# Will this change to a Trainium2 kernel pass its check?

The kernel runs 3 model parts in a row (qwen306, citri, f5) on the 8 cores of one Trainium2 chip. It is written with Tile and Bass and kept as a source tree under src/, which a build step joins into one file. The check builds it, runs it in the instruction-level simulator with the race detector on, and compares the outputs with a reference. The source before the change passes.

## The change

~~~diff
--- a/src/qwen306/attn.py
+++ b/src/qwen306/attn.py
@@ -14,11 +14,13 @@
     top = stat[:, N_MAX + h : N_MAX + h + 1]
     softmax.row_max(nc, top, ps[:, :end])
     nc.vector.tensor_scalar(k.sb("q.diag", j % 2)[:, h, :], k.consts.ident[:], top, None, ALU.mult)
+def next_bank(k):
+    k.turn_st += 1
+    return B_ST[k.turn_st % len(B_ST)]
 def weigh(k, j, g):
     nc, qkt, pt = k.nc, k.sb("q.qkt"), k.sb("q.pt", j % 2)
     n = min(2, j + 1 - g)
-    ps = k.bank(B_ST[(k.turn_st) % len(B_ST)], [P, n, HEADS, P], F32, "st")
-    k.turn_st += 1
+    ps = k.bank(next_bank(k), [P, n, HEADS, P], F32, "st")
     for i in range(n):
         key = g + i
         nc.tensor.matmul(ps[:, i], lhsT=qkt[:, 2, key * P : (key + 1) * P], rhs=qkt[:, 0:2, j * P : (j + 1) * P], start=True, stop=False)
--- a/src/qwen306/boot.py
+++ b/src/qwen306/boot.py
@@ -12,11 +12,12 @@
     for n, _, _ in WEIGHTS:
         w = k.sb(f"q.w{n}")
         burst(k, f"w{n}", [(w, w[:], k.ins[f"qwen306_w_{n}"][:, :].rearrange("(p k) c -> p k c", k=KT))])
+def load_gains(k):
+    rows = k.sb("q.rows")
+    burst(k, "gains", [(rows, rows[:, at : at + size], k.ins[f"qwen306_{n}"][:].unsqueeze(0)) for n, at, size in GAINS], k.nc.scalar)
 def load_tables(k):
-    raw, rows = k.sb("q.raw"), k.sb("q.rows")
-    moves = [(rows, rows[:, at : at + size], k.ins[f"qwen306_{n}"][:].unsqueeze(0)) for n, at, size in GAINS]
-    moves += [(raw, raw[:, i, :, :], k.ins[f"qwen306_{n}"][:, :].rearrange("(p r) c -> p r c", p=P)) for i, n in enumerate(("cos", "sin"))]
-    burst(k, "tables", moves)
+    raw = k.sb("q.raw")
+    burst(k, "tables", [(raw, raw[:, i, :, :], k.ins[f"qwen306_{n}"][:, :].rearrange("(p r) c -> p r c", p=P)) for i, n in enumerate(("cos", "sin"))])
 def load_own(k, pid):
     nc, x, own = k.nc, k.ins["qwen306_x"], k.sb("q.own")
     nc.sync.dma_start(own[:LEN_B, :], x[bass.ds(pid * LEN_B + FIRST_B, LEN_B), :])
--- a/src/qwen306/pipeline.py
+++ b/src/qwen306/pipeline.py
@@ -2,49 +2,53 @@
 from src.common.types import ENG
 from src.qwen306 import attn, boot, proj, qkv
 from src.qwen306.config import B_EARLY, B_GRAM, B_QKV, B_TURN, B_XT, HEADS, TILES
-AHEAD = 4
+AHEAD = 3
 def prologue(k):
     warm.hold(k, B_TURN, 6)
+    qkv.turn_x(k, 0, B_XT[0])
+    qkv.row_scale(k, 0, B_GRAM)
+    warm.hold(k, B_TURN, 8)
+    boot.spread_gains(k)
+    boot.fold_gain(k)
+    qkv.scale_rows(k, 0, qkv.project(k, 0, B_EARLY[0]))
+    qkv.turn_x(k, 1, B_XT[1])
+    qkv.row_scale(k, 1, B_GRAM)
+    boot.turn_rows(k)
+    ps = qkv.project(k, 1, B_EARLY[2])
+    boot.turn_columns(k)
+    qkv.scale_rows(k, 1, ps)
+    qkv.turn_x(k, 2, B_XT[2])
+    qkv.row_scale(k, 2, B_GRAM)
+    qkv.turn_x(k, 3, B_XT[0])
+    qkv.scale_rows(k, 2, qkv.project(k, 2, B_EARLY[0]))
+    qkv.row_scale(k, 3, B_GRAM)
+    qkv.turn_x(k, 4, B_XT[1])
     for j in range(2):
-        qkv.turn_x(k, j, B_XT[j])
-        qkv.row_scale(k, j, B_GRAM)
-    boot.spread_gains(k)
-    boot.turn_rows(k)
-    boot.fold_gain(k)
-    for j in range(AHEAD):
-        ps = qkv.project(k, j, B_EARLY[0])
-        if j == 0:
-            boot.turn_columns(k)
-        qkv.scale_rows(k, j, ps)
-        qkv.turn_x(k, j + 2, B_XT[j % 3])
-        if j + 2 <= AHEAD:
-            qkv.row_scale(k, j + 2, B_GRAM)
-        if j >= 2:
-            qkv.rope(k, j - 2)
-            qkv.turn_qk(k, j - 2)
+        qkv.rope(k, j)
+        qkv.turn_qk(k, j)
     for h in range(HEADS):
         attn.scores(k, 0, h)
 def step(k, j):
-    ahead = j + 1 < TILES
-    if ahead:
+    groups = list(range(0, j + 1, 2))
+    if j + 1 < TILES:
         attn.scores(k, j + 1, 0)
-    if j + 2 < TILES:
-        qkv.rope(k, j + 2)
-    groups = list(range(0, j + 1, 2))
     for g in groups[:2]:
         attn.weigh(k, j, g)
-    if ahead:
+    if j + 1 < TILES:
         attn.scores(k, j + 1, 1)
     for g in groups[2:]:
         attn.weigh(k, j, g)
+    if j:
+        attn.turn_mix(k, j - 1)
+    ps = qkv.project(k, j + AHEAD, B_QKV) if j + AHEAD < TILES else None
     if j + 2 < TILES:
+        qkv.rope(k, j + 2)
         qkv.turn_qk(k, j + 2)
+    if ps:
+        qkv.scale_rows(k, j + AHEAD, ps)
     attn.mix(k, j)
-    if j + AHEAD < TILES:
-        qkv.scale_rows(k, j + AHEAD, qkv.project(k, j + AHEAD, B_QKV))
-    attn.turn_mix(k, j)
     if j + AHEAD + 1 < TILES:
-        qkv.row_scale(k, j + AHEAD + 1, B_QKV)
+        qkv.row_scale(k, j + AHEAD + 1, attn.next_bank(k))
     if j + AHEAD + 2 < TILES:
         qkv.turn_x(k, j + AHEAD + 2, B_TURN)
 def run(k):
@@ -55,7 +59,7 @@
     with k.tc.manual_schedule(engines={ENG.PE, ENG.Activation, ENG.DVE}):
         for j in range(TILES):
             step(k, j)
-            if j == 2:
+            if j == 3:
                 proj.send_early(k, x)
     proj.send_late(k, x)
     warm.hold(k, B_QKV, 14)
--- a/src/schedule.py
+++ b/src/schedule.py
@@ -62,10 +62,11 @@
     with k.tc.manual_schedule(engines={ENG.SP, ENG.Pool, ENG.DVE}):
         warm.start(k)
         k.consts = consts.Consts(k)
+        q_boot.load_gains(k)
         q_boot.load_x(k, range(1))
+        q_boot.load_weights(k)
+        q_boot.load_x(k, range(1, 2))
         q_boot.load_tables(k)
-        q_boot.load_x(k, range(1, 2))
-        q_boot.load_weights(k)
         q_boot.load_x(k, range(2, q_config.TILES))
         for j in range(q_config.TILES):
             k.nc.gpsimd.memset(k.sb("q.qkv", j)[:, 512:513], 1.0)
~~~

## Review

No result precedes this look. The diff moves the calls of mix and turn_mix of src/qwen306/attn.py within step and adds next_bank. Which banks and tiles do scores, weigh, mix and turn_mix in attn.py use, and which engines write them?

~~~text
$ cat -n src/qwen306/attn.py | sed -n '1,60p'
1	from src.common import softmax
2	from src.common.types import ACT, ALU, F32, P
3	from src.qwen306.config import B_PV, B_S, B_ST, B_TURN, HEAD, HEADS
4	N_MAX, N_INV = 8, 10
5	def scores(k, j, h):
6	    nc, qkt, stat, end = k.nc, k.sb("q.qkt"), k.sb("q.stat", j), (j + 1) * P
7	    one = end <= 512
8	    ps = k.bank(B_S + h if one else B_S, [P, 512 if one else 1024], F32, "s")
9	    query = qkt[:, h, j * P : end]
10	    for c in range(0, end, 512):
11	        e = min(end, c + 512)
12	        nc.tensor.matmul(ps[:, c:e], lhsT=query, rhs=qkt[:, 2, c:e], start=True, stop=e < end)
13	    nc.tensor.matmul(ps[:, j * P : end], lhsT=k.consts.ident[:], rhs=k.consts.causal[:], start=False, stop=True)
14	    top = stat[:, N_MAX + h : N_MAX + h + 1]
15	    softmax.row_max(nc, top, ps[:, :end])
16	    nc.vector.tensor_scalar(k.sb("q.diag", j % 2)[:, h, :], k.consts.ident[:], top, None, ALU.mult)
17	def weigh(k, j, g):
18	    nc, qkt, pt = k.nc, k.sb("q.qkt"), k.sb("q.pt", j % 2)
19	    n = min(2, j + 1 - g)
20	    ps = k.bank(B_ST[(k.turn_st) % len(B_ST)], [P, n, HEADS, P], F32, "st")
21	    k.turn_st += 1
22	    for i in range(n):
23	        key = g + i
24	        nc.tensor.matmul(ps[:, i], lhsT=qkt[:, 2, key * P : (key + 1) * P], rhs=qkt[:, 0:2, j * P : (j + 1) * P], start=True, stop=False)
25	        if key == j:
26	            nc.tensor.matmul(ps[:, i], lhsT=k.consts.ident[:], rhs=k.consts.causal_t[:], start=False, stop=False)
27	        nc.tensor.matmul(ps[:, i], lhsT=k.consts.ones[:], rhs=k.sb("q.diag", j % 2)[:], start=False, stop=True)
28	    nc.scalar.activation(pt[:, g : g + n], ps[:], ACT.Exp)
29	def mix(k, j):
30	    nc, pt, stat, out = k.nc, k.sb("q.pt", j % 2), k.sb("q.stat", j), k.sb("q.mixrow", j % 2)
31	    ps = k.bank(B_PV, [P, HEADS, HEAD + 1], F32, "pv")
32	    for h in range(HEADS):
33	        for i in range(j + 1):
34	            nc.tensor.matmul(ps[:, h, :], lhsT=pt[:, i, h, :], rhs=k.sb("q.qkv", i)[:, 384:513], start=i == 0, stop=i == j)
35	    inv = stat[:, N_INV : N_INV + HEADS]
36	    nc.vector.reciprocal(inv, ps[:, :, HEAD])
37	    for h in range(HEADS):
38	        nc.scalar.activation(out[:, h, :], ps[:, h, :HEAD], ACT.Copy, scale=inv[:, h : h + 1])
39	def turn_mix(k, j):
40	    nc, row = k.nc, k.sb("q.mixrow", j % 2)
41	    ps = k.bank(B_TURN, [P, HEADS, P], k.sb("q.mixrow").dtype, "mixt")
42	    for h in range(HEADS):
43	        nc.tensor.transpose(ps[:, h, :], row[:, h, :], k.consts.ident[:])
44	    nc.vector.tensor_copy(k.sb("q.mix")[:, :, j * P : (j + 1) * P], ps[:])
~~~

attn.py lines 17-44 answer for three of them: weigh uses B_ST banks, mix B_PV, turn_mix B_TURN; turn_mix transposes q.mixrow j % 2 and line 44 copies columns of tile j into q.mix. The changed step calls turn_mix for j - 1 only. What does src/qwen306/pipeline.py do after the loop over TILES, where the last tile would need its turn?

~~~text
$ cat -n src/qwen306/pipeline.py | sed -n '1,70p'
1	from src.common import warm
2	from src.common.types import ENG
3	from src.qwen306 import attn, boot, proj, qkv
4	from src.qwen306.config import B_EARLY, B_GRAM, B_QKV, B_TURN, B_XT, HEADS, TILES
5	AHEAD = 4
6	def prologue(k):
7	    warm.hold(k, B_TURN, 6)
8	    for j in range(2):
9	        qkv.turn_x(k, j, B_XT[j])
10	        qkv.row_scale(k, j, B_GRAM)
11	    boot.spread_gains(k)
12	    boot.turn_rows(k)
13	    boot.fold_gain(k)
14	    for j in range(AHEAD):
15	        ps = qkv.project(k, j, B_EARLY[0])
16	        if j == 0:
17	            boot.turn_columns(k)
18	        qkv.scale_rows(k, j, ps)
19	        qkv.turn_x(k, j + 2, B_XT[j % 3])
20	        if j + 2 <= AHEAD:
21	            qkv.row_scale(k, j + 2, B_GRAM)
22	        if j >= 2:
23	            qkv.rope(k, j - 2)
24	            qkv.turn_qk(k, j - 2)
25	    for h in range(HEADS):
26	        attn.scores(k, 0, h)
27	def step(k, j):
28	    ahead = j + 1 < TILES
29	    if ahead:
30	        attn.scores(k, j + 1, 0)
31	    if j + 2 < TILES:
32	        qkv.rope(k, j + 2)
33	    groups = list(range(0, j + 1, 2))
34	    for g in groups[:2]:
35	        attn.weigh(k, j, g)
36	    if ahead:
37	        attn.scores(k, j + 1, 1)
38	    for g in groups[2:]:
39	        attn.weigh(k, j, g)
40	    if j + 2 < TILES:
41	        qkv.turn_qk(k, j + 2)
42	    attn.mix(k, j)
43	    if j + AHEAD < TILES:
44	        qkv.scale_rows(k, j + AHEAD, qkv.project(k, j + AHEAD, B_QKV))
45	    attn.turn_mix(k, j)
46	    if j + AHEAD + 1 < TILES:
47	        qkv.row_scale(k, j + AHEAD + 1, B_QKV)
48	    if j + AHEAD + 2 < TILES:
49	        qkv.turn_x(k, j + AHEAD + 2, B_TURN)
50	def run(k):
51	    k.turn_st = 0
52	    with k.tc.manual_schedule(engines={ENG.PE, ENG.Activation, ENG.DVE, ENG.Pool}):
53	        prologue(k)
54	    x = proj.open_exchange(k)
55	    with k.tc.manual_schedule(engines={ENG.PE, ENG.Activation, ENG.DVE}):
56	        for j in range(TILES):
57	            step(k, j)
58	            if j == 2:
59	                proj.send_early(k, x)
60	    proj.send_late(k, x)
61	    warm.hold(k, B_QKV, 14)
62	    x.close()
~~~

pipeline.py lines 56-62 show send_early inside the loop, send_late and warm.hold after it, and no turn_mix after the loop in that file. Does src/qwen306/proj.py, imported at line 3, turn the last tile, and which columns of q.mix do send_early (moved by the diff from j 2 to j 3) and send_late read?

~~~text
$ cat -n src/qwen306/proj.py | sed -n '1,60p'
1	from src.common.exchange import Exchange
2	from src.common.matmul import accumulate, flip
3	from src.common.norms import inv_sqrt, mean_square
4	from src.common.types import ALU, F32, P
5	from src.qwen306.config import B_H2, B_PROJ, EPS, FIRST_B, KT, LEN_B, WIDTH
6	WORD = "R p h (S t) -> S p (R h) t"
7	def open_exchange(k):
8	    every = k.sb("q.mixall")
9	    return Exchange(k, "mix", [every[:, :, LEN_B:], every[:, :, :LEN_B]])
10	def send_early(k, x):
11	    x.send(k.sb("q.mix")[:, :, :FIRST_B], scatter=WORD)
12	def send_late(k, x):
13	    x.send(k.sb("q.mix")[:, :, FIRST_B:], scatter=WORD)
14	def project(k):
15	    nc, every, x1 = k.nc, k.sb("q.mixall"), k.sb("q.x1")
16	    ps = k.bank(B_PROJ, [P, WIDTH], F32, "wo")
17	    for n in range(2):
18	        col = slice(512 * n, 512 * n + 512)
19	        accumulate(nc, ps[:, col], [(every[:, c, :], k.stream.take(f"q.wo{c // 4}")[:, c % 4, col]) for c in range(16)])
20	        nc.vector.tensor_tensor(x1[:, col], ps[:, col], k.sb("q.own")[:, col], ALU.add)
21	    for i in range(4):
22	        k.stream.done(f"q.wo{i}")
23	def norm(k):
24	    nc, x1, h2, stat = k.nc, k.sb("q.x1"), k.sb("q.h2"), k.sb("q.stat2")
25	    mean_square(nc, stat[:, 0:1], x1[:], WIDTH, k.sb("q.waste")[:])
26	    inv_sqrt(k, stat[:, 1:2], stat[:, 0:1], EPS)
27	    nc.vector.tensor_scalar(h2[:], x1[:], stat[:, 1:2], None, ALU.mult)
28	    ps = flip(k, B_H2, [h2[:, i * P : (i + 1) * P] for i in range(KT)], P, "h2t")
29	    for i in range(KT):
30	        nc.vector.tensor_scalar(k.sb("q.h2t")[:, i, :], ps[:, i, :], k.vec.col("qwen306_g_m", i), None, ALU.mult)
~~~

The same reading of pipeline.py lines 56-62 left the last tile open, since no turn_mix stands after the loop in that file and the changed step turns j - 1 only. At which lines of src/ is turn_mix called, and where are q.mix, q.mixrow, turn_st and the B_ names of the diff defined or used?

~~~text
$ grep -rnE 'turn_mix|q\.mix|turn_st|AHEAD|B_(EARLY|GRAM|QKV|TURN|XT|ST|S|PV)\b' src
src/citri/config.py:6:B_XT, B_U, B_HT, B_HID, B_Y, B_SE = 7, (0, 1), 2, (3, 4, 0, 1), 5, 6
src/citri/out.py:1:from src.citri.config import B_XT, KT, OWN
src/citri/out.py:19:    ps = flip(k, B_XT, [k.sb("c.out")[:, t, :] for t in range(KT)], OWN, "y1")
src/citri/entry.py:2:from src.citri.config import B_XT, B_Y, HALO, KT, OWN, TAPS, name
src/citri/entry.py:29:    ps = flip(k, B_XT, [y0[:OWN, i * P : (i + 1) * P] for i in range(KT)], P, "cxt")
src/qwen306/boot.py:5:from src.qwen306.config import B_EARLY, FIRST_B, HEAD, KT, LEN_A, LEN_B, SCALE, TILES
src/qwen306/boot.py:26:    ps = k.bank(B_EARLY[1], [P, 512], F32, "gains")
src/qwen306/boot.py:45:    ps = k.bank(B_EARLY[2], [P, 8, P], BF16, "trig")
src/qwen306/boot.py:52:    ps = k.bank(B_EARLY[1], [P, TILES, P], BF16, "trig2")
src/qwen306/proj.py:8:    every = k.sb("q.mixall")
src/qwen306/proj.py:11:    x.send(k.sb("q.mix")[:, :, :FIRST_B], scatter=WORD)
src/qwen306/proj.py:13:    x.send(k.sb("q.mix")[:, :, FIRST_B:], scatter=WORD)
src/qwen306/proj.py:15:    nc, every, x1 = k.nc, k.sb("q.mixall"), k.sb("q.x1")
src/qwen306/config.py:9:B_S, B_ST, B_PV, B_QKV, B_TURN = 0, (2, 3, 4), 5, 6, 7
src/qwen306/config.py:10:B_XT, B_EARLY, B_GRAM = (2, 3, 4), (6, 0, 1), 5
src/qwen306/attn.py:3:from src.qwen306.config import B_PV, B_S, B_ST, B_TURN, HEAD, HEADS
src/qwen306/attn.py:8:    ps = k.bank(B_S + h if one else B_S, [P, 512 if one else 1024], F32, "s")
src/qwen306/attn.py:20:    ps = k.bank(B_ST[(k.turn_st) % len(B_ST)], [P, n, HEADS, P], F32, "st")
src/qwen306/attn.py:21:    k.turn_st += 1
src/qwen306/attn.py:30:    nc, pt, stat, out = k.nc, k.sb("q.pt", j % 2), k.sb("q.stat", j), k.sb("q.mixrow", j % 2)
src/qwen306/attn.py:31:    ps = k.bank(B_PV, [P, HEADS, HEAD + 1], F32, "pv")
src/qwen306/attn.py:39:def turn_mix(k, j):
src/qwen306/attn.py:40:    nc, row = k.nc, k.sb("q.mixrow", j % 2)
src/qwen306/attn.py:41:    ps = k.bank(B_TURN, [P, HEADS, P], k.sb("q.mixrow").dtype, "mixt")
src/qwen306/attn.py:44:    nc.vector.tensor_copy(k.sb("q.mix")[:, :, j * P : (j + 1) * P], ps[:])
src/qwen306/plan.py:25:    p.add("q.mixrow", [P, HEADS, HEAD], BF16, b, z, copies=2)
src/qwen306/plan.py:26:    p.add("q.mix", [P, HEADS, TOKENS], BF16, b, z)
src/qwen306/plan.py:27:    p.add("q.mixall", [P, 16, P], BF16, b, "q_proj")
src/qwen306/qkv.py:4:from src.qwen306.config import B_TURN, EPS, HEAD, KT, WIDTH
src/qwen306/qkv.py:43:    ps = flip(k, B_TURN, [out[:, h * HEAD : (h + 1) * HEAD] for h in range(3)], P, "qkt")
src/qwen306/pipeline.py:4:from src.qwen306.config import B_EARLY, B_GRAM, B_QKV, B_TURN, B_XT, HEADS, TILES
src/qwen306/pipeline.py:5:AHEAD = 4
src/qwen306/pipeline.py:7:    warm.hold(k, B_TURN, 6)
src/qwen306/pipeline.py:9:        qkv.turn_x(k, j, B_XT[j])
src/qwen306/pipeline.py:10:        qkv.row_scale(k, j, B_GRAM)
src/qwen306/pipeline.py:14:    for j in range(AHEAD):
src/qwen306/pipeline.py:15:        ps = qkv.project(k, j, B_EARLY[0])
src/qwen306/pipeline.py:19:        qkv.turn_x(k, j + 2, B_XT[j % 3])
src/qwen306/pipeline.py:20:        if j + 2 <= AHEAD:
src/qwen306/pipeline.py:21:            qkv.row_scale(k, j + 2, B_GRAM)
(56 lines in all)
~~~

proj.py lines 10-13 split q.mix at FIRST_B and call no turn_mix; the grep printed 40 of 56 hits, with the rest cut off. In src/qwen306/config.py, what are TILES and FIRST_B, so that the tile whose turn_mix is absent and the columns of each send can be placed?

~~~text
$ cat -n src/qwen306/config.py | sed -n '1,40p'
1	NAME = "qwen306"
2	TOKENS, WIDTH, HIDDEN = 1024, 1024, 3072
3	HEADS, HEAD = 2, 128
4	TILES, KT = TOKENS // 128, WIDTH // 128
5	FIRST_B, LEN_B, LEN_A = 384, 80, 48
6	SCALE, EPS = 0.088388348, 1e-6
7	COLS = ("core_a", "core_b", "hbm")
8	SHARDS = {"qwen306_w_q": (None, COLS), "qwen306_w_k": (None, COLS), "qwen306_w_v": (None, COLS)}
9	B_S, B_ST, B_PV, B_QKV, B_TURN = 0, (2, 3, 4), 5, 6, 7
10	B_XT, B_EARLY, B_GRAM = (2, 3, 4), (6, 0, 1), 5
11	B_PROJ, B_H2, B_GATE, B_UP, B_HID, B_DOWN = 6, 4, (0, 2), (1, 3), (4, 5), 6
12	VECTORS = [("qwen306_g_m", 8)]
~~~

The grep pointed to src/qwen306/plan.py lines 25-26, where q.mixrow has two copies and q.mix spans TOKENS columns. What lifetimes and copies does plan.py give those tiles and the q.raw, q.rows, q.qkv and x tiles that the diff loads or reorders?

~~~text
$ cat -n src/qwen306/plan.py | sed -n '1,50p'
1	from src.common.stream import Load
2	from src.common.types import BF16, F32, P
3	from src.qwen306.config import HEAD, HEADS, KT, TILES, TOKENS, WIDTH
4	def buffers(p):
5	    a, b, z = "q_boot", "q_attn", "q_attn"
6	    p.add("q.x", [P, WIDTH], BF16, a, z, copies=TILES)
7	    p.add("q.xt", [P, KT, P], BF16, a, z, copies=TILES)
8	    p.add("q.wqkv", [P, KT, 512], BF16, a, z)
9	    for n, cols in (("q", 256), ("k", 128), ("v", 128)):
10	        p.add(f"q.w{n}", [P, KT, cols], BF16, a)
11	    p.add("q.rows", [1, 1280], BF16, a)
12	    p.add("q.ga", [P, KT], F32, a)
13	    p.add("q.raw", [P, 2, 8, 64], BF16, a)
14	    p.add("q.flat", [P, TOKENS], BF16, a)
15	    p.add("q.trig", [P, TILES, 2, 64], BF16, a, z)
16	    p.add("q.gain", [P, 3, HEAD], BF16, a, z)
17	    p.add("q.stat", [P, 16], F32, a, z, copies=TILES)
18	    p.add("q.waste", [P, WIDTH], BF16, a, "q_proj")
19	    p.add("q.qkv", [P, 528], BF16, a, z, copies=TILES)
20	    p.add("q.rope", [P, 3, 384], BF16, a, z, copies=2)
21	    p.add("q.roped", [P, 384], BF16, a, z, copies=2)
22	    p.add("q.qkt", [P, 3, TOKENS], BF16, b, z)
23	    p.add("q.diag", [P, HEADS, P], BF16, b, z, copies=2)
24	    p.add("q.pt", [P, TILES, HEADS, P], BF16, b, z, copies=2)
25	    p.add("q.mixrow", [P, HEADS, HEAD], BF16, b, z, copies=2)
26	    p.add("q.mix", [P, HEADS, TOKENS], BF16, b, z)
27	    p.add("q.mixall", [P, 16, P], BF16, b, "q_proj")
28	    p.add("q.own", [P, WIDTH], BF16, a, "q_proj")
29	    p.add("q.x1", [P, WIDTH], F32, "q_proj", "q_ffn")
30	    p.add("q.stat2", [P, 4], F32, "q_proj")
31	    p.add("q.h2", [P, WIDTH], BF16, "q_proj")
32	    p.add("q.h2t", [P, KT, P], BF16, "q_proj", "q_ffn")
33	    p.add("q.act", [P, 512], BF16, "q_ffn", copies=2)
34	    p.add("q.hid", [P, 512], BF16, "q_ffn", copies=2)
35	    p.add("q.hidt", [P, 24, P], BF16, "q_ffn")
36	    p.add("q.y0", [P, WIDTH], BF16, "q_ffn", "c_0")
37	    p.add("q.y0all", [P, 8, WIDTH], BF16, "q_ffn", "c_1")
38	def loads():
39	    out = [Load(f"q.wo{i}", "qwen306_w_o", (512 * i, 512 * i + 512), (0, WIDTH)) for i in range(4)]
40	    for j in range(3):
41	        for w in ("gate", "up"):
42	            out += [Load(f"q.{w}{j}{half}", f"qwen306_w_{w}", (512 * half, 512 * half + 512), (1024 * j, 1024 * j + 1024)) for half in range(2)]
43	    out += [Load(f"q.down{i}", "qwen306_w_down", (512 * i, 512 * i + 512), (0, WIDTH)) for i in range(6)]
44	    return out
~~~

TILES is 8 and FIRST_B is 384, so early reads tiles 0 to 2 and late tiles 3 to 7; plan.py line 26 gives q.mix one copy. Open hazards: q.mix 896 to 1024 unwritten, B_EARLY reuse, burst semaphore or queue order, row_scale in a weigh bank, boot order. In boot.py, how do burst and the gain and trig functions use queues, semaphores and banks?

~~~text
$ cat -n src/qwen306/boot.py | sed -n '1,62p'
1	import concourse.bass as bass
2	from src.common.matmul import accumulate
3	from src.common.stream import burst
4	from src.common.types import ACT, ALU, BF16, F32, P
5	from src.qwen306.config import B_EARLY, FIRST_B, HEAD, KT, LEN_A, LEN_B, SCALE, TILES
6	GAINS = (("g_a", 0, 1024), ("g_qn", 1024, HEAD), ("g_kn", 1024 + HEAD, HEAD))
7	WEIGHTS = (("q", 0, 256), ("k", 256, 384), ("v", 384, 512))
8	def load_x(k, tiles):
9	    for j in tiles:
10	        burst(k, f"x{j}", [(k.sb("q.x", j), k.sb("q.x", j)[:], k.ins["qwen306_x"][j * P : (j + 1) * P, :])])
11	def load_weights(k):
12	    for n, _, _ in WEIGHTS:
13	        w = k.sb(f"q.w{n}")
14	        burst(k, f"w{n}", [(w, w[:], k.ins[f"qwen306_w_{n}"][:, :].rearrange("(p k) c -> p k c", k=KT))])
15	def load_tables(k):
16	    raw, rows = k.sb("q.raw"), k.sb("q.rows")
17	    moves = [(rows, rows[:, at : at + size], k.ins[f"qwen306_{n}"][:].unsqueeze(0)) for n, at, size in GAINS]
18	    moves += [(raw, raw[:, i, :, :], k.ins[f"qwen306_{n}"][:, :].rearrange("(p r) c -> p r c", p=P)) for i, n in enumerate(("cos", "sin"))]
19	    burst(k, "tables", moves)
20	def load_own(k, pid):
21	    nc, x, own = k.nc, k.ins["qwen306_x"], k.sb("q.own")
22	    nc.sync.dma_start(own[:LEN_B, :], x[bass.ds(pid * LEN_B + FIRST_B, LEN_B), :])
23	    nc.sync.dma_start(own[LEN_B:, :], x[bass.ds(pid * LEN_A, LEN_A), :])
24	def spread_gains(k):
25	    nc, rows, ga, gain, ones = k.nc, k.sb("q.rows"), k.sb("q.ga"), k.sb("q.gain"), k.consts.ones
26	    ps = k.bank(B_EARLY[1], [P, 512], F32, "gains")
27	    by_tile = rows[:, : KT * P].rearrange("o (p k) -> o k p", k=KT)
28	    for i in range(KT):
29	        accumulate(nc, ps[:, 256 + i : 257 + i], [(by_tile[:, i, :], ones[0:1, 0:1])])
30	    accumulate(nc, ps[:, :256], [(ones[0:1, :], rows[:, KT * P :])])
31	    nc.vector.tensor_copy(ga[:], ps[:, 256 : 256 + KT])
32	    for h, (source, scale) in enumerate(((0, SCALE), (0, SCALE), (1, 1.0))):
33	        nc.scalar.activation(gain[:, h, :], ps[:, source * HEAD : (source + 1) * HEAD], ACT.Copy, scale=scale)
34	def fold_gain(k):
35	    w, ga = k.sb("q.wqkv"), k.sb("q.ga")
36	    for i in range(KT):
37	        g = ga[:, i : i + 1]
38	        for n, lo, hi in WEIGHTS:
39	            if n == "v":
40	                k.nc.scalar.activation(w[:, i, lo:hi], k.sb(f"q.w{n}")[:, i, :], ACT.Copy, scale=g)
41	            else:
42	                k.nc.vector.tensor_scalar(w[:, i, lo:hi], k.sb(f"q.w{n}")[:, i, :], g, None, ALU.mult)
43	def turn_rows(k):
44	    nc, raw, flat = k.nc, k.sb("q.raw"), k.sb("q.flat")
45	    ps = k.bank(B_EARLY[2], [P, 8, P], BF16, "trig")
46	    for r in range(8):
47	        for i in range(2):
48	            nc.tensor.transpose(ps[64 * i : 64 * i + 64, r, :], raw[:, i, r, :], k.consts.ident[:])
49	    nc.scalar.activation(flat[:].rearrange("q (p r) -> q p r", r=8), ps[:].rearrange("q r p -> q p r"), ACT.Copy)
50	def turn_columns(k):
51	    nc, flat, trig = k.nc, k.sb("q.flat"), k.sb("q.trig")
52	    ps = k.bank(B_EARLY[1], [P, TILES, P], BF16, "trig2")
53	    for j in range(TILES):
54	        nc.tensor.transpose(ps[:, j, :], flat[:, j * P : (j + 1) * P], k.consts.ident[:])
55	    nc.scalar.activation(trig[:], ps[:].rearrange("p j (i c) -> p j i c", i=2), ACT.Copy)
~~~

Of the same open hazards, the orders of turn_x, row_scale, project, scale_rows, rope and turn_qk rest on src/qwen306/qkv.py, imported at pipeline.py line 3. Which tiles and banks does each function read and write, and which tile must precede each?

~~~text
$ cat -n src/qwen306/qkv.py | sed -n '1,60p'
1	from src.common.matmul import accumulate, flip
2	from src.common.norms import inv_sqrt, mean_square
3	from src.common.types import ACT, ALU, F32, P
4	from src.qwen306.config import B_TURN, EPS, HEAD, KT, WIDTH
5	S_MS, S_R, H_MS, H_R = 0, 1, 2, 5
6	def row_scale(k, j, bank):
7	    nc, stat, xt = k.nc, k.sb("q.stat", j), k.sb("q.xt", j)
8	    ps = k.bank(bank, [P, P], F32, "gram")
9	    accumulate(nc, ps[:], [(xt[:, i, :], xt[:, i, :]) for i in range(KT)])
10	    square = stat[:, S_MS : S_MS + 1]
11	    nc.vector.scalar_tensor_tensor(k.sb("q.waste")[:, :P], ps[:], 1.0 / WIDTH, k.consts.ident[:], ALU.mult, ALU.mult, accum_out=square)
12	    inv_sqrt(k, stat[:, S_R : S_R + 1], square, EPS)
13	def turn_x(k, j, bank):
14	    x = k.sb("q.x", j)[:].rearrange("t (p i) -> t i p", i=KT)
15	    ps = flip(k, bank, [x[:, i, :] for i in range(KT)], P, "xt")
16	    k.nc.vector.tensor_copy(k.sb("q.xt", j)[:], ps[:])
17	def project(k, j, bank):
18	    xt, w = k.sb("q.xt", j), k.sb("q.wqkv")
19	    ps = k.bank(bank, [P, 512], F32, "qkv")
20	    accumulate(k.nc, ps[:], [(xt[:, i, :], w[:, i, :]) for i in range(KT)])
21	    return ps
22	def scale_rows(k, j, ps):
23	    stat, qkv = k.sb("q.stat", j), k.sb("q.qkv", j)
24	    k.nc.scalar.activation(qkv[:, :512], ps[:], ACT.Copy, scale=stat[:, S_R : S_R + 1])
25	    for h in range(3):
26	        mean_square(k.nc, stat[:, H_MS + h : H_MS + h + 1], qkv[:, h * HEAD : (h + 1) * HEAD], HEAD, k.sb("q.waste")[:, :HEAD])
27	    inv_sqrt(k, stat[:, H_R : H_R + 3], stat[:, H_MS : H_MS + 3], EPS)
28	def rope(k, j):
29	    nc, stat, qkv, gain, trig = k.nc, k.sb("q.stat", j), k.sb("q.qkv", j), k.sb("q.gain"), k.sb("q.trig")
30	    work, out = k.sb("q.rope", j % 2), k.sb("q.roped", j % 2)
31	    for h in range(3):
32	        part = slice(h * HEAD, (h + 1) * HEAD)
33	        nc.vector.scalar_tensor_tensor(work[:, 0, part], qkv[:, part], stat[:, H_R + h : H_R + h + 1], gain[:, h, :], ALU.mult, ALU.mult)
34	    halves = lambda ap: ap.rearrange("p (h s c) -> p h s c", h=3, s=2)
35	    src, straight, cross, turned = (halves(ap) for ap in (work[:, 0, :], work[:, 1, :], work[:, 2, :], out[:]))
36	    cos, sin = (trig[:, j, i, :].unsqueeze(1).to_broadcast([P, 3, 64]) for i in range(2))
37	    for s, op in ((0, ALU.subtract), (1, ALU.add)):
38	        nc.vector.tensor_tensor(straight[:, :, s, :], src[:, :, s, :], cos, ALU.mult)
39	        nc.vector.tensor_tensor(cross[:, :, s, :], src[:, :, 1 - s, :], sin, ALU.mult)
40	        nc.vector.tensor_tensor(turned[:, :, s, :], straight[:, :, s, :], cross[:, :, s, :], op)
41	def turn_qk(k, j):
42	    out = k.sb("q.roped", j % 2)
43	    ps = flip(k, B_TURN, [out[:, h * HEAD : (h + 1) * HEAD] for h in range(3)], P, "qkt")
44	    k.nc.scalar.activation(k.sb("q.qkt")[:, :, j * P : (j + 1) * P], ps[:], ACT.Copy)
~~~

proj.py lines 11-13 hand slices of q.mix to Exchange.send, which proj.py line 1 takes from src/common/exchange.py. How does the exchange move its source, and where in src/ is a bank or a buffer tile placed, released or filled in advance, which would decide whether columns 896 to 1024 hold anything?

~~~text
$ grep -rnE 'def (bank|sb|send|burst|hold|open|close|start)\b|\.(release|tile|dma_start|memset)\(|swap_default|tile_critical' src
src/citri/squeeze.py:10:    k.nc.gpsimd.memset(packs[:], 0.0)
src/citri/squeeze.py:12:def send(k, b, x, y):
src/citri/entry.py:24:    k.nc.gpsimd.memset(all_edges[:], 0.0)
src/schedule.py:71:            k.nc.gpsimd.memset(k.sb("q.qkv", j)[:, 512:513], 1.0)
src/qwen306/boot.py:22:    nc.sync.dma_start(own[:LEN_B, :], x[bass.ds(pid * LEN_B + FIRST_B, LEN_B), :])
src/qwen306/boot.py:23:    nc.sync.dma_start(own[LEN_B:, :], x[bass.ds(pid * LEN_A, LEN_A), :])
src/qwen306/out.py:5:def send(k, x):
src/common/warm.py:5:def start(k):
src/common/warm.py:6:    k.nc.vector.memset(k.sb("warm")[:], 0.0)
src/common/warm.py:7:def hold(k, bank, count, after=None):
src/common/ctx.py:5:    def sb(self, name, copy=0):
src/common/ctx.py:6:        return self.arena.tile(name, copy)
src/common/ctx.py:7:    def bank(self, first, shape, dtype, name="ps"):
src/common/arena.py:64:        return self.sbuf.tile(shape, dtype, name=label, tag=label, offset=b.offset + (copy % b.copies) * b.each)
src/common/arena.py:65:    def bank(self, first, shape, dtype, name):
src/common/arena.py:69:        return self.psum.tile(list(shape), dtype, name=label, tag=label, offset=first * BANK)
src/common/home.py:5:    k.nc.sync.dma_start(out, src, cond=k.pid_sync < 1)
src/common/stream.py:33:            with self.k.tc.tile_critical(name=f"load_{load.name}", done={(self.sems[slot], 16 * len(load.parts)): [t]}) as section:
src/common/stream.py:35:                    self.k.nc.sync.dma_start(dst, src).then_inc(self.sems[slot], 16)
src/common/stream.py:53:def burst(k, name, moves, engine=None):
src/common/stream.py:58:    with k.tc.tile_critical(name=f"burst_{name}", done={(sem, 16 * len(moves)): tiles}):
src/common/stream.py:60:            (engine or k.nc.sync).dma_start(dst, src).then_inc(sem, 16)
src/common/consts.py:17:        nc.vector.memset(self.minus_half[:], -0.5)
src/common/consts.py:19:        nc.vector.memset(self.ones32[:], 1.0)
src/common/consts.py:20:        nc.vector.memset(self.ones[:], 1.0)
src/common/consts.py:21:        nc.vector.memset(self.causal[:], 0.0)
src/common/consts.py:22:        nc.vector.memset(self.ident32[:], 1.0)
src/common/consts.py:26:        nc.vector.memset(self.causal_t[:], 0.0)
src/common/vectors.py:18:        self.k.nc.gpsimd.memset(self.k.sb(f"vec.{sheet.name}.rows")[:], 0.0)
src/common/exchange.py:11:    def send(self, in_, gather=None, scatter=None):
src/common/exchange.py:31:    def close(self):
src/f5/qkv.py:4:    k.nc.vector.memset(k.sb("f.v")[:], 1.0)
src/f5/qkv.py:5:    k.nc.vector.memset(k.sb("f.qkt")[HEAD:, :, :], 1.0)
src/f5/out.py:6:def send(k, x, half):
~~~

boot.py and qkv.py show banks 0 and 1 each taken by k.bank calls in the order of the prologue, and the grep pointed to stream.py line 53 for burst and arena.py line 65 for bank. Does each burst own its semaphore, and does the new Activation queue of load_gains wait on anything?

~~~text
$ cat -n src/common/stream.py | sed -n '1,62p'
1	from src.common.order import wait_for
2	from src.common.types import BF16, P, row_bytes
3	SLOT = 8192
4	SLOTS, MORE = 12, 4
5	def plan(p, first, grown, last):
6	    p.add("ring", [P, SLOT // 2], BF16, first, last, copies=SLOTS)
7	    p.add("ring.more", [P, SLOT // 2], BF16, grown, last, copies=MORE)
8	class Part:
9	    def __init__(self, source, rows, cols, at=0):
10	        self.source, self.rows, self.cols, self.at = source, rows, cols, at
11	class Load:
12	    def __init__(self, name, source=None, rows=None, cols=None, parts=None):
13	        self.name, self.parts = name, parts or [Part(source, rows, cols)]
14	        rows = self.parts[0].rows
15	        self.shape = [P, (rows[1] - rows[0]) // P, sum(p.cols[1] - p.cols[0] for p in self.parts)]
16	        assert row_bytes(self.shape, BF16) <= SLOT, name
17	    def moves(self, tile, ins):
18	        for p in self.parts:
19	            (r0, r1), (c0, c1) = p.rows, p.cols
20	            yield tile[:, :, p.at : p.at + c1 - c0], ins[p.source][r0:r1, c0:c1].rearrange("(k p) c -> p k c", p=P)
21	class Stream:
22	    def __init__(self, k, loads):
23	        self.k, self.loads, self.next, self.freed, self.eager, self.slots = k, loads, 0, 0, True, SLOTS
24	        self.tiles = {}
25	        self.sems = [k.tc.alloc_semaphore(f"ring{i}") for i in range(SLOTS + MORE)]
26	    def fill(self, count, after=None):
27	        for _ in range(min(count, len(self.loads) - self.next)):
28	            n, load = self.next, self.loads[self.next]
29	            slot = n % (SLOTS + MORE)
30	            assert n - self.freed < self.slots, load.name
31	            home = ("ring", slot) if slot < SLOTS else ("ring.more", slot - SLOTS)
32	            t = self.k.arena.fresh(*home, load.shape)
33	            with self.k.tc.tile_critical(name=f"load_{load.name}", done={(self.sems[slot], 16 * len(load.parts)): [t]}) as section:
34	                for dst, src in load.moves(t, self.k.ins):
35	                    self.k.nc.sync.dma_start(dst, src).then_inc(self.sems[slot], 16)
36	            if after is not None:
37	                wait_for(self.k, section, after, "the wires carry an exchange until then")
38	                after = None
39	            self.tiles[load.name] = t
40	            self.next += 1
41	    def take(self, name):
42	        return self.tiles[name]
43	    def done(self, name):
44	        assert self.loads[self.freed].name == name, f"{name} is used out of order"
45	        self.freed += 1
46	        if self.eager:
47	            self.fill(1)
48	    def top_up(self, count, after):
49	        self.fill(min(count, self.freed + self.slots - self.next), after)
50	    def grow(self):
51	        self.slots += MORE
52	        self.top_up(MORE, None)
53	def burst(k, name, moves, engine=None):
54	    sem, tiles = k.tc.alloc_semaphore(f"burst_{name}"), []
55	    for t, _, _ in moves:
56	        if not any(t is u for u in tiles):
57	            tiles.append(t)
58	    with k.tc.tile_critical(name=f"burst_{name}", done={(sem, 16 * len(moves)): tiles}):
59	        for _, dst, src in moves:
60	            (engine or k.nc.sync).dma_start(dst, src).then_inc(sem, 16)
~~~

The grep showed arena.py lines 64 and 69 placing tiles at fixed offsets. How does arena.py decide which buffer lies at an offset and until when, for q.mix, whose columns 896 to 1024 lack a writer, and for bank reuse by equal or new labels, as with next_bank and B_EARLY?

~~~text
$ cat -n src/common/arena.py | sed -n '15,70p'
15	        self.stages = {s: i for i, s in enumerate(stages)}
16	        self.buffers = {}
17	    def add(self, name, shape, dtype, first, last=None, copies=1):
18	        assert name not in self.buffers, name
19	        a, b = self.stages[first], self.stages[last or first]
20	        assert a <= b, (name, first, last)
21	        self.buffers[name] = Buffer(name, shape, dtype, a, b, copies)
22	    def pack(self):
23	        items = list(self.buffers.values())
24	        span = lambda b: b.last - b.first
25	        orders = [
26	            lambda b: (-span(b), b.first, -b.total),
27	            lambda b: (-b.total, b.first),
28	            lambda b: (-b.total * (span(b) + 1), b.first),
29	            lambda b: (b.first, -span(b), -b.total),
30	        ]
31	        best = min((self.fit(sorted(items, key=o)) for o in orders), key=lambda m: m[0])
32	        assert best[0] <= SBUF_LIMIT, f"{best[0]} bytes of a partition; live at once: {self.floor()}"
33	        for b in items:
34	            b.offset = best[1][b.name]
35	        return best[0]
36	    def fit(self, items):
37	        at, placed = {}, []
38	        for b in items:
39	            live = sorted((at[o.name], at[o.name] + o.total) for o in placed if o.first <= b.last and b.first <= o.last)
40	            pos = 0
41	            for lo, hi in live:
42	                if pos + b.total <= lo:
43	                    break
44	                pos = max(pos, hi)
45	            at[b.name] = pos
46	            placed.append(b)
47	        return max(at[b.name] + b.total for b in items), at
48	    def floor(self):
49	        return {s: sum(b.total for b in self.buffers.values() if b.first <= i <= b.last) for s, i in self.stages.items()}
50	class Arena:
51	    def __init__(self, plan, sbuf, psum):
52	        self.plan, self.sbuf, self.psum = plan, sbuf, psum
53	        self.live, self.count = {}, 0
54	    def tile(self, name, copy=0):
55	        if (name, copy) not in self.live:
56	            self.live[name, copy] = self.fresh(name, copy)
57	        return self.live[name, copy]
58	    def fresh(self, name, copy=0, shape=None, dtype=None):
59	        b = self.plan.buffers[name]
60	        self.count += 1
61	        shape, dtype = list(shape or b.shape), dtype or b.dtype
62	        assert row_bytes(shape, dtype) <= b.each, name
63	        label = f"{name}_{copy}_{self.count}".replace(".", "_")
64	        return self.sbuf.tile(shape, dtype, name=label, tag=label, offset=b.offset + (copy % b.copies) * b.each)
65	    def bank(self, first, shape, dtype, name):
66	        self.count += 1
67	        label = f"{name}_{self.count}".replace(".", "_")
68	        assert first * BANK + row_bytes(shape, dtype) <= 8 * BANK and shape[0] <= P, label
69	        return self.psum.tile(list(shape), dtype, name=label, tag=label, offset=first * BANK)
~~~

The grep pointed to src/common/exchange.py line 11 for send, used by proj.py lines 11 and 13, and line 31 for close. Does send move the source slice whole, including q.mix columns 896 to 1024, by a DMA that reads SBUF, and what order does it declare?

~~~text
$ cat -n src/common/exchange.py | sed -n '1,45p'
1	from concourse.libnrt import ArmIdentity, get_dma_mask_from_physical, logical_to_physical_core_id
2	from src.common.types import CORES, ENG
3	ALL = [list(range(CORES))]
4	NODE = 128
5	class Exchange:
6	    def __init__(self, k, name, outs):
7	        self.k, self.name, self.outs = k, name, outs
8	        self.flow = k.tc.collective(replica_groups=ALL, shared_outs=outs, sems=len(outs))
9	        self.handle = self.flow.__enter__()
10	        self.due, self.sent = {}, 0
11	    def send(self, in_, gather=None, scatter=None):
12	        i, self.sent = self.sent, self.sent + 1
13	        word = {"repeat": gather} if gather else {"rearrange": scatter}
14	        self.due[i] = self.handle.remote_dma_broadcast_einops(self.outs[i], in_, remote_sem=self.handle.sems[i], **word)
15	    def deliver(self, moves):
16	        i, self.sent = self.sent, self.sent + 1
17	        sem, out = self.handle.sems[i], self.outs[i]
18	        for arm in self.k.tc.SwitchCoreId([ENG.Pool], n=NODE):
19	            me, first = arm.logical % CORES, arm.logical - arm.logical % CORES
20	            place = [int(logical_to_physical_core_id(first + r)) for r in range(CORES)]
21	            if not moves[me]:
22	                self.handle.wait_entry_barrier(synchronizes=[out])
23	            for rank, dst, src in moves[me]:
24	                at, wires = ArmIdentity(place[rank], n=NODE).pa, get_dma_mask_from_physical(int(arm), place[rank])
25	                self.handle.remote_dma(dst, src, remote_sem=sem, pid=at.pnc, routing_id=at.rid, dma_engine_mask=wires)
26	            due = sum(get_dma_mask_from_physical(place[r], int(arm)).bit_count() for r in range(CORES) for m in moves[r] if m[0] == me)
27	            if due:
28	                self.handle.wait_inc(sem, due, acquire=[out])
29	    def receive(self, i, hold=False):
30	        self.handle.wait_inc(self.handle.sems[i], self.due.pop(i), acquire=[self.outs[i]], block_collective=hold)
31	    def close(self):
32	        for i in sorted(self.due):
33	            self.receive(i)
34	        self.flow.__exit__(None, None, None)
~~~

Exchange.send at exchange.py line 14 passes its whole source slice to the broadcast. stream.py lines 54-60 give each burst its own semaphore. Arena.bank at lines 65-69 makes a new tile per bank use; its release rule in lib/ was not read. Late columns 384 to 1024 include 896 to 1024, which turn_mix(7) would write. Does the run stop at that read of unwritten q.mix?

## Verdict

1. The change delays turn_mix: step j turns j - 1. TILES is 8 (config.py lines 2 and 4), so the last step turns 6. pipeline.py lines 56-62 and proj.py lines 10-13 add no turn of 7.
2. Before, pipeline.py line 45 turned every j, so attn.py line 44 wrote q.mix columns 896 to 1024. Now that write has no caller in the lines read. proj.py line 13 still sends columns 384 to 1024, and exchange.py line 14 passes the slice whole. plan.py line 26 gives one copy; arena.py line 64 makes the tile without filling it. This fires.
3. Early send: FIRST_B is 384, tiles 0 to 2. Step 3 turns tile 2 before the moved send. Closed.
4. q.mixrow: turn_mix(j - 1) reads the other copy before mix(j) writes its own. Closed.
5. AHEAD 3: the prologue turns x to 4, scales to 3 and projects to 2; step j does j + 5, j + 4 and j + 3, so each input comes earlier. Closed.
6. Bursts: stream.py lines 54-60 allocate one semaphore per burst and list its tiles in done= under the full count. Count closed; the Activation queue is likely harmless.
7. B_EARLY and next_bank: uses are separate tiles by arena.py lines 65-69, whose release rule was not read. A cycle or race there stays open, weighed as unlikely.
8. The unwritten read weighs most.

Forecast: bad read.

## The check

~~~text
tile_stack_qwen306_citri_f5.py: 41 modules, 1386 lines
E   concourse.bass_interp.WorkerFailure: Worker process crashed during simulation: 1 (exit code 1), 2 (exit code 1), 3 (exit code 1), 4 (exit code 1), 5 (exit code 1), 6 (exit code 1), 7 (exit code 1), 8 (exit code 1)
E   Worker 1 raised RuntimeError: Attempt to read data for sbuf tensor q_mix_0_104_671 (id: 76) accessed memory that's partially uninitialized [len(self.mem_ids) = 205]
E   caused by RuntimeError: in instruction I-1155: OpDebugInfo(OpDebugInfoData { op_name: None, tensorizer_id: None, filename: Some("tile_stack_qwen306_citri_f5.py"), lineno: Some(233), bass_funcname: Some("common_exchange__Exchange.send"), kernel_name: Some("test_tile_stack_qwen306_citri_f5:timed_kernel"), 
E   (The other workers' errors are in this exception's `raised`, and on stderr.)
1 failed
~~~

## Finding the cause

The run did stop at that read: every worker's crash is listed, and worker 1's message names a partially uninitialized q_mix tensor read in Exchange.send. How do the loop and its end stand in the changed src/qwen306/pipeline.py, and is any turn_mix call there for tile 7?

~~~text
$ cat -n src/qwen306/pipeline.py | sed -n '28,67p'
28	        qkv.turn_qk(k, j)
29	    for h in range(HEADS):
30	        attn.scores(k, 0, h)
31	def step(k, j):
32	    groups = list(range(0, j + 1, 2))
33	    if j + 1 < TILES:
34	        attn.scores(k, j + 1, 0)
35	    for g in groups[:2]:
36	        attn.weigh(k, j, g)
37	    if j + 1 < TILES:
38	        attn.scores(k, j + 1, 1)
39	    for g in groups[2:]:
40	        attn.weigh(k, j, g)
41	    if j:
42	        attn.turn_mix(k, j - 1)
43	    ps = qkv.project(k, j + AHEAD, B_QKV) if j + AHEAD < TILES else None
44	    if j + 2 < TILES:
45	        qkv.rope(k, j + 2)
46	        qkv.turn_qk(k, j + 2)
47	    if ps:
48	        qkv.scale_rows(k, j + AHEAD, ps)
49	    attn.mix(k, j)
50	    if j + AHEAD + 1 < TILES:
51	        qkv.row_scale(k, j + AHEAD + 1, attn.next_bank(k))
52	    if j + AHEAD + 2 < TILES:
53	        qkv.turn_x(k, j + AHEAD + 2, B_TURN)
54	def run(k):
55	    k.turn_st = 0
56	    with k.tc.manual_schedule(engines={ENG.PE, ENG.Activation, ENG.DVE, ENG.Pool}):
57	        prologue(k)
58	    x = proj.open_exchange(k)
59	    with k.tc.manual_schedule(engines={ENG.PE, ENG.Activation, ENG.DVE}):
60	        for j in range(TILES):
61	            step(k, j)
62	            if j == 3:
63	                proj.send_early(k, x)
64	    proj.send_late(k, x)
65	    warm.hold(k, B_QKV, 14)
66	    x.close()
~~~

The failure message names Exchange.send but not which of the two sends of q.mix it is. Where in src/ is turn_mix called after the change, so that the complete list shows whether any caller turns tile 7 before send_late?

~~~text
$ grep -rnE 'turn_mix|send_early|send_late' src
src/qwen306/proj.py:10:def send_early(k, x):
src/qwen306/proj.py:12:def send_late(k, x):
src/qwen306/attn.py:41:def turn_mix(k, j):
src/qwen306/pipeline.py:42:        attn.turn_mix(k, j - 1)
src/qwen306/pipeline.py:63:                proj.send_early(k, x)
src/qwen306/pipeline.py:64:    proj.send_late(k, x)
~~~

The printed result leaves out which columns were uninitialized. Does check.log give, beside the q_mix message, the access pattern, offsets or sizes of the read?

~~~text
$ grep -rnE 'q_mix_0|uninitialized|mem_ids' check.log
34:RuntimeError: Attempt to read data for sbuf tensor q_mix_0_104_671 (id: 76) accessed memory that's partially uninitialized [len(self.mem_ids) = 205]
52:RuntimeError: Attempt to read data for sbuf tensor q_mix_0_104_671 (id: 76) accessed memory that's partially uninitialized [len(self.mem_ids) = 205]
70:RuntimeError: Attempt to read data for sbuf tensor q_mix_0_104_671 (id: 76) accessed memory that's partially uninitialized [len(self.mem_ids) = 205]
88:RuntimeError: Attempt to read data for sbuf tensor q_mix_0_104_671 (id: 76) accessed memory that's partially uninitialized [len(self.mem_ids) = 205]
106:RuntimeError: Attempt to read data for sbuf tensor q_mix_0_104_671 (id: 76) accessed memory that's partially uninitialized [len(self.mem_ids) = 205]
124:RuntimeError: Attempt to read data for sbuf tensor q_mix_0_104_671 (id: 76) accessed memory that's partially uninitialized [len(self.mem_ids) = 205]
142:RuntimeError: Attempt to read data for sbuf tensor q_mix_0_104_671 (id: 76) accessed memory that's partially uninitialized [len(self.mem_ids) = 205]
160:RuntimeError: Attempt to read data for sbuf tensor q_mix_0_104_671 (id: 76) accessed memory that's partially uninitialized [len(self.mem_ids) = 205]
175:E   Worker 1 raised RuntimeError: Attempt to read data for sbuf tensor q_mix_0_104_671 (id: 76) accessed memory that's partially uninitialized [len(self.mem_ids) = 205]
~~~

check.log repeats the q_mix message without a column or offset. The complete grep shows one caller of turn_mix, pipeline.py line 42, with j - 1; hence no call for tile 7. Does one turn of the last tile, issued after the loop and still inside the manual schedule, remove the unwritten read before send_late?

The message names q_mix_0_104_671, partially uninitialized when Exchange.send reads it. The change replaced turn_mix(k, j) in step by the guarded turn_mix(k, j - 1), now pipeline.py lines 41-42, and a grep over src/ shows no other caller. With TILES 8, step 7 turns tile 6 and then mixes tile 7 at line 49, so the row of tile 7 stays in q.mixrow and q.mix columns 7 * 128 = 896 to 1024 are unwritten. send_late, line 64, reads columns 384 to 1024. The early send reads columns 0 to 384, whose tiles 0 to 2 are turned by the end of step 3, so the late send is the one that fails. The delay lacks its final turn.

~~~diff
--- a/src/qwen306/pipeline.py
+++ b/src/qwen306/pipeline.py
@@ -61,6 +61,7 @@
             step(k, j)
             if j == 3:
                 proj.send_early(k, x)
+        attn.turn_mix(k, TILES - 1)
     proj.send_late(k, x)
     warm.hold(k, B_QKV, 14)
     x.close()
~~~

The added turn writes columns 896 to 1024 of q.mix after mix(7) and before send_late, so the q_mix error should go. The check likely passes; the open point is the bank release order in lib/, which was not read.

~~~text
tile_stack_qwen306_citri_f5.py: 41 modules, 1387 lines
Relative error of output 0 in the simulator: 3.323e-03
Relative error of output 1 in the simulator: 3.894e-03
Relative error of output 2 in the simulator: 4.717e-03
1 passed
~~~

## Why

In src/qwen306/pipeline.py the change replaced turn_mix(k, j) in step by turn_mix(k, j - 1) under "if j". With TILES equal to 8, step 7 turned tile 6 and no call turned tile 7, so columns 896 to 1024 of q.mix had no writer. send_late in src/qwen306/proj.py still sent columns 384 to 1024, and the run ended with q_mix_0_104_671 partially uninitialized in Exchange.send. The message names neither the columns nor the send; the source points to the late one. One added line, turn_mix(k, TILES - 1) after the loop and before send_late, made the check pass, which bears the cause out.

Here the check failed when the late send of q.mix had no turn of tile 7 before it, and passed when all 8 tiles were turned ahead of that send.

Read before the verdict: src/qwen306/attn.py:1-60, src/qwen306/pipeline.py:1-70, src/qwen306/proj.py:1-60, src/qwen306/config.py:1-40, src/qwen306/plan.py:1-50, src/qwen306/boot.py:1-62, src/qwen306/qkv.py:1-60, src/common/stream.py:1-62, src/common/arena.py:15-70, src/common/exchange.py:1-45.
